# Will this change to a Trainium2 kernel pass its check?

The kernel runs 3 model parts in a row (ditl, mixerb, mamba370) on the 8 cores of one Trainium2 chip. It is written with Tile and Bass and kept as a source tree under src/, which a build step joins into one file. The check builds it, runs it in the instruction-level simulator with the race detector on, and compares the outputs with a reference. The source before the change passes.

## The change

~~~diff
--- a/src/common/setup.py
+++ b/src/common/setup.py
@@ -3,7 +3,7 @@
     ("one", [128, 128], F32), ("id32", [128, 128], F32), ("id", [128, 128], BF16), 
     ("ones", [128, 128], BF16), ("sel", [128, 48], BF16), ("fold32", [128, 32], F32),
     ("blk3", [128, 3, 32], F32), ("blk4", [128, 4, 32], F32), ("blkr", [128, 3, 32], F32), ("mhalf", [128, 4], F32),
-    ("zero", [128, 128], F32), ("mask32", [128, 128], F32), ("mask", [128, 128], BF16), ("junk", [128, 4], F32), ("epsr", [1, 132], F32),
+    ("zero", [128, 128], F32), ("mask32", [128, 128], F32), ("mask", [128, 128], BF16), ("junk", [128, 4], F32), ("heard", [128, 8, 4], F32), ("epsr", [1, 132], F32),
 ]
 def first(k, c):
     t, g, v, p0, d0 = k.t, k.pool, k.dve, c.pool, c.dve
--- a/src/ditl/attention.py
+++ b/src/ditl/attention.py
@@ -1,7 +1,7 @@
 from src.common import exchange
 from src.common.kit import ACT, ALU, AX, bf16, f32
-T_AT, A_AT = (1, 2, 4, 6), (3, 5, 7, 8)
-M_AT, C_AT, X_AT = (1, 2, 3, 4), (7, 8, 11, 12), (10, 14)
+T_AT, A_AT = (1, 2, 6, 8), (5, 7, 9, 10)
+M_AT, C_AT, X_AT = (1, 2, 3, 4), (5, 6, 11, 12), (10, 14)
 T_BANK = (4, 7)
 def scores(k, c, half):
     t, p = k.t, k.pe
@@ -15,7 +15,7 @@
     c.pe += 4
     c.scores = c.pe - 3
 def weigh(k, c, half, between, behind):
-    t, p, v, a0, d0 = k.t, k.pe, k.dve, c.act, c.dve
+    t, p, v, p0, a0, d0 = k.t, k.pe, k.dve, c.pe, c.act, c.dve
     g = lambda n: getattr(t, n + str(half))
     mx, sm, rc, mix, pr, pT = *(g(n) for n in ("mx", "sm", "rc", "mix")), t.pr, t.pT
     def maximum(u):
@@ -59,13 +59,14 @@
     for u in range(4):
         maximum(u)
         exponential(u)
-    c.act, c.dve = a0 + 4, d0 + 4
+    c.act = a0 + 4
+    behind(k, c)
+    transposed(0), transposed(1), copied(0), copied(1)
+    c.pe, c.dve = p0 + 2, d0 + 6
     between(k, c)
-    behind(k, c)
-    p0 = c.pe
-    copied(0), copied(1), normalized(0), copied(2), copied(3), normalized(1)
-    transposed(0), transposed(1), result(0), transposed(2), result(1), transposed(3), result(2), result(3)
-    c.pe, c.dve = p0 + 8, d0 + 14
+    normalized(0), copied(2), copied(3), normalized(1)
+    result(0), transposed(2), result(1), transposed(3), result(2), result(3)
+    c.pe, c.dve = p0 + 10, d0 + 14
     c.bank[0:4] = [(k.ACT, a0 + 1 + u) for u in range(4)]
     c.bank[4], c.bank[7], c.bank[6] = (k.DVE, d0 + C_AT[2]), (k.DVE, d0 + C_AT[3]), (k.DVE, d0 + 14)
 def prepare(k, c, half):
--- a/src/ditl/qkv.py
+++ b/src/ditl/qkv.py
@@ -30,18 +30,20 @@
     c.kT = a0 + 1
     c.bank[K] = (k.ACT, a0 + 1)
     query_bias(k, c, 1, p0 + 2)
-def values(k, c):
+def values(k, c, tiles):
     t, p = k.t, k.pe
-    p.wait_ge(*c.bank[V])
-    wait(k, p, cfg.L_WV)
-    wait(k, p, cfg.L_VB)
-    for tt in range(4):
+    if 0 in tiles:
+        p.wait_ge(*c.bank[V])
+        wait(k, p, cfg.L_WV)
+        wait(k, p, cfg.L_VB)
+    for tt in tiles:
         out = f32(k, V)[:, tt * 128:tt * 128 + 128]
         p.matmul(out, lhsT=t.ones[0:1, :], rhs=t.bv[:], start=tt == 0, stop=False)
         for kk in range(8):
             mm = p.matmul(out, lhsT=t.hT[:, kk, tt * 128:tt * 128 + 128], rhs=t.wv[:, kk, :], start=False, stop=kk == 7 and tt == 3)
-    mm.then_inc(k.PE, 1)
-    c.pe = c.values = c.pe + 1
+    if 3 in tiles:
+        mm.then_inc(k.PE, 1)
+        c.pe = c.values = c.pe + 1
 def copy_values(k, c):
     t = k.t
     k.act.wait_ge(k.PE, c.values)
--- a/src/schedule.py
+++ b/src/schedule.py
@@ -1,4 +1,4 @@
-from src.common import setup, stream, warm
+from src.common import exchange, setup, stream, warm
 from src.common.arena import end_of
 from src.common.exchange import ARRIVED, LEFT
 from src.common.kit import ALU, start_counts
@@ -17,7 +17,7 @@
 R3 = (end_of(R2), dplan.RESULT + mplan.WEIGHTS + bplan.WEIGHTS)
 RB = (R2[0], bplan.ACTS)
 REGIONS = [RA, RL, RT, RO, RF, R0, R1, RM, R2, R3, RB]
-ARRIVALS = ["modA", "modB", "mix1a", "mix1b", "mix0a", "mix0b", "h21", "h20", "rs1a", "rs1b", "rs0a", "rs0b", "y01", "y00",
+ARRIVALS = ["first", "modA", "modB", "mix1a", "mix1b", "mix0a", "mix0b", "h21", "h20", "rs1a", "rs1b", "rs0a", "rs0b", "y01", "y00",
             "th0", "th1", "c0a", "c0b", "c1a", "c1b", "xn0", "xn1", "xT", "ba", "bb", "y2"]
 GATES = ["modA", "mix1b", "h21", "th0"]
 def all_loads(k, pid):
@@ -47,7 +47,7 @@
     load(mcfg.SECOND, len(bundles), "th0")
     mamba(k, c, x)
     e = k.pool
-    for n in ("y01", "y00", "xn1", "y2"):
+    for n in ("first", "y01", "y00", "xn1", "y2"):
         e.wait_ge(getattr(k.X, n), ARRIVED)
     e.wait_ge(k.sent, c.sent)
     e.wait_ge(k.DVE, c.dve)
@@ -61,6 +61,7 @@
 def ditl_front(k, c):
     t = k.t
     setup.first(k, c)
+    exchange.gather_slots(k, c, t.heard[:], t.junk[:], "first")
     setup.rest(k, c)
     mod.silu_cond(k, c)
     norm1.stats_on_act(k, c, 0)
@@ -73,28 +74,28 @@
     k.dve.wait_ge(k.DVE, c.dve)
     mod.send(k, c, t.mineA, t.mA, t.vcolA[:, dcfg.BMA:dcfg.BMA + 2], 4, at, "modA")
     norm1.scale(k, c, 0, g - 1, ALU.add)
-    warm.spin(k, c, 2, 7)
+    warm.spin(k, c, 1, 7)
     norm1.scale(k, c, 1, g)
-    warm.spin(k, c, 2, 7)
+    warm.spin(k, c, 1, 7)
     norm1.stats(k, c, 3)
     norm1.scale(k, c, 2, g + 1)
-    warm.spin(k, c, 3, 7)
     norm1.scale(k, c, 3, g + 2)
     mod.columns(k, c, dcfg.L_VB, t.vrowB[:], t.vcolB[:, 0:22], 5)
     c.vcolB = c.dve
     warm.spin(k, c, 2, 7)
     norm1.modulate(k, c)
     qkv.keys_and_queries(k, c)
+    qkv.values(k, c, (0,))
     attention.scores(k, c, 1)
-    qkv.values(k, c)
-    mod.product(k, c, t.wmB, 4, dcfg.L_WMB, 4)
-    c.mod_read = c.pe
+    qkv.values(k, c, (1, 2, 3))
     attention.weigh(k, c, 1, second_modulation, qkv.copy_values)
 def second_modulation(k, c):
     t = k.t
-    mod.columns(k, c, dcfg.L_WMB, t.vrowB2[:], t.vcolB[:, 22:26], 7)
+    mod.product(k, c, t.wmB, 4, dcfg.L_WMB, 0)
+    c.mod_read = c.pe
+    mod.columns(k, c, dcfg.L_WMB, t.vrowB2[:], t.vcolB[:, 22:26], 1)
     k.dve.wait_ge(k.DVE, c.dve)
-    mod.send(k, c, t.mineB, t.mB, t.vcolB[:, dcfg.BMB:dcfg.BMB + 4], 4, c.mod_read, "modB")
+    mod.send(k, c, t.mineB, t.mB, t.vcolB[:, dcfg.BMB:dcfg.BMB + 4], 0, c.mod_read, "modB")
 def ditl_back(k, c):
     bfold.constants(k, c)
     warm.spin(k, c, 2, 5)
~~~

## Review

The diff rewrites the order in which weigh calls its nested functions and the constants T_AT, A_AT and C_AT; M_AT keeps its values. This read of src/ditl/attention.py asks what each nested function waits for, which counts each constant feeds, and which PSUM banks the scores, transposes and results occupy.

~~~text
$ cat -n src/ditl/attention.py | sed -n '1,80p'
1	from src.common import exchange
2	from src.common.kit import ACT, ALU, AX, bf16, f32
3	T_AT, A_AT = (1, 2, 4, 6), (3, 5, 7, 8)
4	M_AT, C_AT, X_AT = (1, 2, 3, 4), (7, 8, 11, 12), (10, 14)
5	T_BANK = (4, 7)
6	def scores(k, c, half):
7	    t, p = k.t, k.pe
8	    p.wait_ge(k.ACT, c.kT)
9	    p.wait_ge(k.DVE, c.qT)
10	    for u in range(4):
11	        i, hs = u // 2, slice(u % 2 * 64, u % 2 * 64 + 64)
12	        q0 = half * 256 + i * 128
13	        p.wait_ge(*c.bank[u])
14	        p.matmul(f32(k, u), lhsT=t.qT[hs, q0:q0 + 128], rhs=t.kT[hs, :], start=True, stop=True).then_inc(k.PE, 1)
15	    c.pe += 4
16	    c.scores = c.pe - 3
17	def weigh(k, c, half, between, behind):
18	    t, p, v, a0, d0 = k.t, k.pe, k.dve, c.act, c.dve
19	    g = lambda n: getattr(t, n + str(half))
20	    mx, sm, rc, mix, pr, pT = *(g(n) for n in ("mx", "sm", "rc", "mix")), t.pr, t.pT
21	    def maximum(u):
22	        v.wait_ge(k.PE, c.scores + u)
23	        v.tensor_reduce(mx[:, u:u + 1], f32(k, u), AX.X, ALU.max, negate=True).then_inc(k.DVE, 1)
24	    def exponential(u):
25	        k.act.wait_ge(k.DVE, d0 + M_AT[u])
26	        k.act.activation(pr[:, u, :], f32(k, u), ACT.Exp, bias=mx[:, u:u + 1], accum_out=sm[:, u:u + 1]).then_inc(k.ACT, 1)
27	    def transposed(u):
28	        p.wait_ge(k.ACT, a0 + 1 + u)
29	        p.wait_ge(*(c.bank[T_BANK[u]] if u < 2 else (k.DVE, d0 + C_AT[u - 2])))
30	        for kt in range(4):
31	            mm = p.transpose(bf16(k, T_BANK[u % 2])[:, kt * 128:kt * 128 + 128], pr[:, u, kt * 128:kt * 128 + 128], t.id[:])
32	        mm.then_inc(k.PE, 1)
33	    def copied(u):
34	        v.wait_ge(k.PE, p0 + T_AT[u])
35	        if u >= 2:
36	            v.wait_ge(k.PE, p0 + A_AT[u - 2])
37	        v.tensor_copy(pT[:, 0, u % 2].rearrange("p t c -> p (t c)"), bf16(k, T_BANK[u % 2], 512)).then_inc(k.DVE, 1)
38	    def result(u):
39	        if u == 0:
40	            p.wait_ge(k.ACT, c.val)
41	            p.wait_ge(*c.bank[6])
42	        p.wait_ge(k.DVE, d0 + C_AT[u])
43	        if u == 2:
44	            p.wait_ge(k.DVE, d0 + X_AT[0])
45	        hs = slice(u % 2 * 64, u % 2 * 64 + 64)
46	        for kt in range(4):
47	            mm = p.matmul(f32(k, 6)[:, u * 64:u * 64 + 64], lhsT=pT[:, 0, u % 2, kt, :], rhs=t.val[:, kt, hs], start=kt == 0, stop=kt == 3)
48	        mm.then_inc(k.PE, 1)
49	    def normalized(i):
50	        s = slice(2 * i, 2 * i + 2)
51	        v.wait_ge(k.ACT, a0 + 2 * i + 2)
52	        v.reciprocal(rc[:, s], sm[:, s]).then_inc(k.DVE, 1)
53	        v.wait_ge(k.DVE, d0 + X_AT[i] - 1)
54	        v.wait_ge(k.PE, p0 + A_AT[2 * i + 1])
55	        v.tensor_tensor(mix[:, i, :].rearrange("p (h e) -> p h e", h=2), f32(k, 6)[:, i * 128:i * 128 + 128].rearrange("p (h e) -> p h e", h=2),
56	                        rc[:, s].unsqueeze(2).to_broadcast([128, 2, 64]), ALU.mult).then_inc(k.DVE, 1)
57	        k.pool.wait_ge(k.DVE, d0 + X_AT[i])
58	        exchange.scatter_tile(k, c, g("mixR")[:, i, :], mix[:, i, :], f"mix{half}{'ab'[i]}")
59	    for u in range(4):
60	        maximum(u)
61	        exponential(u)
62	    c.act, c.dve = a0 + 4, d0 + 4
63	    between(k, c)
64	    behind(k, c)
65	    p0 = c.pe
66	    copied(0), copied(1), normalized(0), copied(2), copied(3), normalized(1)
67	    transposed(0), transposed(1), result(0), transposed(2), result(1), transposed(3), result(2), result(3)
68	    c.pe, c.dve = p0 + 8, d0 + 14
69	    c.bank[0:4] = [(k.ACT, a0 + 1 + u) for u in range(4)]
70	    c.bank[4], c.bank[7], c.bank[6] = (k.DVE, d0 + C_AT[2]), (k.DVE, d0 + C_AT[3]), (k.DVE, d0 + 14)
71	def prepare(k, c, half):
72	    t, p, v, a0, d0 = k.t, k.pe, k.dve, c.act, c.dve
73	    mx, sm = getattr(t, f"mx{half}"), getattr(t, f"sm{half}")
74	    k.pe.wait_ge(k.ACT, c.qT0)
75	    scores(k, c, half)
76	    for u in range(4):
77	        v.wait_ge(k.PE, c.scores + u)
78	        v.tensor_reduce(mx[:, u:u + 1], f32(k, u), AX.X, ALU.max, negate=True).then_inc(k.DVE, 1)
79	        k.act.wait_ge(k.DVE, d0 + 1 + u)
80	        k.act.activation(t.pr[:, u, :], f32(k, u), ACT.Exp, bias=mx[:, u:u + 1], accum_out=sm[:, u:u + 1]).then_inc(k.ACT, 1)
~~~

The lines show that copied waits on p0 + T_AT, and that weigh sets bank[0:4] to ACT counts only, after the call of between, which by the diff now uses banks 0 and 1. The diff's names product, columns, send and gather_slots lead on; where are they defined in src/, and where is gather_slots called?

~~~text
$ grep -rnE 'def (product|columns|send|gather_slots|scatter_tile|first|copy_values)\b|gather_slots\(|mod_read|attention\.|heard|c\.vcolB|query_bias' src
src/ditl/norm2.py:22:    exchange.gather_slots(k, c, g("h2")[:], g("h2T")[:].rearrange("p j s -> p (j s)"), f"h2{half}")
src/ditl/finish.py:20:def send(k, c, half):
src/ditl/qkv.py:5:def query_bias(k, c, half, at):
src/ditl/qkv.py:8:    k.dve.wait_ge(k.DVE, c.vcolB)
src/ditl/qkv.py:27:    k.act.wait_ge(k.DVE, c.vcolB)
src/ditl/qkv.py:32:    query_bias(k, c, 1, p0 + 2)
src/ditl/qkv.py:45:def copy_values(k, c):
src/ditl/modulation.py:22:def columns(k, c, load, src, dst, bank):
src/ditl/modulation.py:31:def product(k, c, w, n, load, bank):
src/ditl/modulation.py:40:def send(k, c, mine, every, bias, bank, at, name):
src/ditl/modulation.py:47:    exchange.gather_slots(k, c, every[:], mine[:], name)
src/ditl/modulation.py:54:    v.wait_ge(k.DVE, c.vcolB)
src/mixerb/channel_mlp.py:66:def send(k, c, b, out):
src/mixerb/fold.py:4:def columns(k, c, bank):
src/schedule.py:44:    k.sp.wait_ge(k.PE, c.mod_read)
src/schedule.py:84:    c.vcolB = c.dve
src/schedule.py:88:    attention.scores(k, c, 1)
src/schedule.py:91:    c.mod_read = c.pe
src/schedule.py:92:    attention.weigh(k, c, 1, second_modulation, qkv.copy_values)
src/schedule.py:97:    mod.send(k, c, t.mineB, t.mB, t.vcolB[:, dcfg.BMB:dcfg.BMB + 4], 4, c.mod_read, "modB")
src/schedule.py:113:    attention.prepare(k, c, 0)
src/schedule.py:119:    attention.transposes(k, c)
src/schedule.py:123:    attention.results(k, c, 0)
src/common/setup.py:8:def first(k, c):
src/common/exchange.py:5:def send(k, c, out, src, name, **pattern):
src/common/exchange.py:9:def scatter_tile(k, c, out, src, name):
src/common/exchange.py:13:def gather_slots(k, c, out, src, name):
src/mamba370/link.py:3:def product(k, c, bank, ready):
src/mamba370/decay.py:9:def columns(k, c):
src/mamba370/rms.py:27:    exchange.gather_slots(k, c, t.xT[:], t.yxs[:], "xT")
~~~

The grep placed product, columns and send in src/ditl/modulation.py, lines 22 to 47, and mod_read in src/schedule.py. This read asks which engine increments how many counts in product and columns, which banks they wait for, and what send waits for and reads now that bank 0 and bank 1 replace 4 and 7.

~~~text
$ cat -n src/ditl/modulation.py | sed -n '1,64p'
1	from src.common import exchange
2	from src.common.kit import ACT, ALU, bf16, f32
3	from src.common.stream import wait
4	from src.ditl import config as cfg
5	def silu_cond(k, c):
6	    t, p0, a0, d0 = k.t, c.pe, c.act, c.dve
7	    wait(k, k.pe, cfg.L_COND)
8	    k.pe.wait_ge(k.DVE, c.ident)
9	    k.pe.transpose(bf16(k, 5, 8), t.vrowA[:], t.id[:8, :8]).then_inc(k.PE, 1)
10	    k.dve.wait_ge(k.PE, p0 + 1)
11	    k.dve.tensor_copy(t.vcolA[:, 0:8], bf16(k, 5, 8)).then_inc(k.DVE, 1)
12	    cond = t.vcolA[:, cfg.COND:cfg.COND + 8]
13	    k.act.wait_ge(k.DVE, d0 + 1)
14	    k.act.activation(t.sg[:], cond, ACT.Tanh, scale=0.5).then_inc(k.ACT, 1)
15	    k.dve.wait_ge(k.ACT, a0 + 1)
16	    k.dve.tensor_scalar(t.sg[:], t.sg[:], 0.5, 0.5, ALU.mult, ALU.add).then_inc(k.DVE, 1)
17	    k.dve.wait_ge(k.DVE, d0 + 2)
18	    k.dve.tensor_tensor(t.sc[:], t.sg[:], cond, ALU.mult).then_inc(k.DVE, 1)
19	    c.pe, c.act, c.dve = p0 + 1, a0 + 1, d0 + 3
20	    c.sc = d0 + 3
21	    c.bank[5] = (k.DVE, d0 + 1)
22	def columns(k, c, load, src, dst, bank):
23	    n = src.shape[0]
24	    wait(k, k.pe, load)
25	    k.pe.wait_ge(*c.bank[bank])
26	    k.pe.transpose(bf16(k, bank, n), src, k.t.id[:n, :n]).then_inc(k.PE, 1)
27	    k.dve.wait_ge(k.PE, c.pe + 1)
28	    k.dve.tensor_copy(dst, bf16(k, bank, n)).then_inc(k.DVE, 1)
29	    c.pe, c.dve = c.pe + 1, c.dve + 1
30	    c.bank[bank] = (k.DVE, c.dve)
31	def product(k, c, w, n, load, bank):
32	    wait(k, k.pe, load)
33	    k.pe.wait_ge(k.DVE, c.sc)
34	    k.pe.wait_ge(*c.bank[bank])
35	    for m in range(n):
36	        for kk in range(8):
37	            mm = k.pe.matmul(f32(k, bank)[:, m:m + 1], lhsT=w[:, kk, m * 128:m * 128 + 128], rhs=k.t.sc[:, kk:kk + 1], start=kk == 0, stop=kk == 7)
38	    mm.then_inc(k.PE, 1)
39	    c.pe += 1
40	def send(k, c, mine, every, bias, bank, at, name):
41	    n = mine.shape[1]
42	    k.dve.wait_ge(k.PE, at)
43	    k.dve.tensor_tensor(mine[:], f32(k, bank, n), bias, ALU.add).then_inc(k.DVE, 1)
44	    c.dve += 1
45	    c.bank[bank] = (k.DVE, c.dve)
46	    k.pool.wait_ge(k.DVE, c.dve)
47	    exchange.gather_slots(k, c, every[:], mine[:], name)
48	GATE1, GATE1_BIAS, SCALE2, SHIFT2, GATE2, GATE2_BIAS = range(6)
49	def gathered(k, c):
50	    t, v, d0 = k.t, k.dve, c.dve
51	    mB = t.mB[:].rearrange("p r n -> p (r n)")
52	    at = lambda j: mB[:, j:j + 8]
53	    v.wait_ge(k.X.modB, exchange.ARRIVED)
54	    v.wait_ge(k.DVE, c.vcolB)
55	    v.tensor_copy(t.mcols[:, GATE1, :], at(cfg.GATE1)).then_inc(k.DVE, 1)
56	    v.tensor_tensor(t.mcols[:, GATE1_BIAS, :], at(cfg.GATE1), t.vcolB[:, cfg.BO:cfg.BO + 8], ALU.mult).then_inc(k.DVE, 1)
57	    v.tensor_scalar(t.mcols[:, SCALE2, :], at(cfg.SCALE2), 1.0, None, ALU.add).then_inc(k.DVE, 1)
58	    v.tensor_copy(t.mcols[:, SHIFT2, :], at(cfg.SHIFT2)).then_inc(k.DVE, 1)
59	    v.tensor_copy(t.mcols[:, GATE2, :], at(cfg.GATE2)).then_inc(k.DVE, 1)
60	    v.tensor_tensor(t.mcols[:, GATE2_BIAS, :], at(cfg.GATE2), t.vcolB[:, cfg.BDN:cfg.BDN + 8], ALU.mult).then_inc(k.DVE, 1)
61	    v.wait_ge(k.DVE, d0 + 6)
62	    v.tensor_copy(t.mhl[:, 0], t.mcols[:]).then_inc(k.DVE, 1)
63	    v.wait_ge(k.DVE, d0 + 7)
64	    v.tensor_tensor(t.mhl[:, 1], t.mcols[:], t.mhl[:, 0], ALU.subtract).then_inc(k.DVE, 1)
~~~

The grep placed exchange.gather_slots at src/common/exchange.py line 13, next to send at line 5, and the diff adds a call of it in ditl_front with junk as the source. This read asks what gather_slots waits for before it sends, on which queue, and which semaphores it increments on the sender and the receivers.

~~~text
$ cat -n src/common/exchange.py | sed -n '1,30p'
1	ARRIVED = LEFT = 16
2	ROWS = "R (S a) c -> S (R a) c"
3	SPREAD = "R (m a) c -> S (R a) m c"
4	SLOTS = "R p m -> S p R m"
5	def send(k, c, out, src, name, **pattern):
6	    local = getattr(k.L, name, None)
7	    c.sent += 16 * (local is None)
8	    k.pool.remote_dma_broadcast_einops(out, src, remote_sem=getattr(k.X, name), local_sem=local or k.sent, **pattern)
9	def scatter_tile(k, c, out, src, name):
10	    send(k, c, out, src, name, rearrange=ROWS)
11	def spread_rows(k, c, out, src, name):
12	    send(k, c, out, src, name, repeat=SPREAD, sizes={"a": 16})
13	def gather_slots(k, c, out, src, name):
14	    send(k, c, out, src, name, repeat=SLOTS)
~~~

The diff hunk of src/common/setup.py adds the tile heard beside junk, and a hunk of src/schedule.py puts the new exchange right after the existing call of setup.first; the grep placed first at line 8. This read asks which engine writes junk, and whether first or rest writes it.

~~~text
$ cat -n src/common/setup.py | sed -n '1,60p'
1	from src.common.kit import ALU, AX, BF16, F32
2	REGION = [
3	    ("one", [128, 128], F32), ("id32", [128, 128], F32), ("id", [128, 128], BF16), 
4	    ("ones", [128, 128], BF16), ("sel", [128, 48], BF16), ("fold32", [128, 32], F32),
5	    ("blk3", [128, 3, 32], F32), ("blk4", [128, 4, 32], F32), ("blkr", [128, 3, 32], F32), ("mhalf", [128, 4], F32),
6	    ("zero", [128, 128], F32), ("mask32", [128, 128], F32), ("mask", [128, 128], BF16), ("junk", [128, 4], F32), ("epsr", [1, 132], F32),
7	]
8	def first(k, c):
9	    t, g, v, p0, d0 = k.t, k.pool, k.dve, c.pool, c.dve
10	    g.memset(t.one[:], 1.0).then_inc(k.POOL, 1)
11	    g.wait_ge(k.POOL, p0 + 1)
12	    g.affine_select(t.id32[:], t.one[:], [[-1, 128]], ALU.is_equal, 0.0, base=0, channel_multiplier=1).then_inc(k.POOL, 1)
13	    g.memset(t.mhalf[:], -0.5).then_inc(k.POOL, 1)
14	    g.memset(t.zero[:], 0.0).then_inc(k.POOL, 1)
15	    g.wait_ge(k.POOL, p0 + 4)
16	    g.tensor_tensor(t.junk[:], t.one[:, :4], t.mhalf[:], ALU.pow).then_inc(k.POOL, 1)
17	    g.affine_select(t.mask32[:], t.zero[:], [[1, 128]], ALU.is_ge, -32768.0, base=0, channel_multiplier=-1).then_inc(k.POOL, 1)
18	    c.pool = c.masked32 = p0 + 6
19	    v.memset(t.ones[:], 1.0).then_inc(k.DVE, 1)
20	    v.wait_ge(k.POOL, p0 + 2)
21	    v.tensor_copy(t.id[:], t.id32[:]).then_inc(k.DVE, 1)
22	    c.dve = c.ident = d0 + 2
23	def rest(k, c):
24	    t, v, d0 = k.t, k.dve, c.dve
25	    v.memset(t.sel[:], 0.0).then_inc(k.DVE, 1)
26	    v.tensor_reduce(t.fold32[:], t.id32[:].rearrange("p (q b) -> p b q", b=32), AX.X, ALU.add).then_inc(k.DVE, 1)
27	    v.memset(t.epsr[:, 0:128], 1.0).then_inc(k.DVE, 1)
28	    for n, value in enumerate((0.0, 1e-6, 0.0)):
29	        v.memset(t.epsr[:, 128 + n:129 + n], value).then_inc(k.DVE, 1)
30	    v.wait_ge(k.DVE, d0 + 2)
31	    v.tensor_tensor(t.sel[:, 16:32], t.fold32[:, 0:16], t.fold32[:, 16:32], ALU.add).then_inc(k.DVE, 1)
32	    rows = t.fold32[:].unsqueeze(1)
33	    v.tensor_scalar(t.blk3[:], rows.to_broadcast([128, 3, 32]), 1.0 / 768, None, ALU.mult).then_inc(k.DVE, 1)
34	    v.tensor_scalar(t.blk4[:], rows.to_broadcast([128, 4, 32]), 1.0 / 1024, None, ALU.mult).then_inc(k.DVE, 1)
35	    v.tensor_scalar(t.blkr[:], rows.to_broadcast([128, 3, 32]), 1.0 / 1024, None, ALU.mult).then_inc(k.DVE, 1)
36	    v.wait_ge(k.DVE, d0 + 10)
37	    v.tensor_scalar(t.blkr[0:32], t.blkr[0:32], 2.0, None, ALU.mult).then_inc(k.DVE, 1)
38	    v.wait_ge(k.POOL, c.masked32)
39	    v.tensor_copy(t.mask[:], t.mask32[:]).then_inc(k.DVE, 1)
40	    c.dve = c.consts = d0 + 12
41	    v.memset(t.pick[:], 0.0).then_inc(k.DVE, 1)
42	    c.dve = c.blank = c.dve + 1
~~~

The diff alters ditl_front, second_modulation, ARRIVALS and the final wait list, all in src/schedule.py. This read asks what c.mod_read protects at line 44, and in what order emit calls the front and back phases.

~~~text
$ cat -n src/schedule.py | sed -n '1,80p'
1	from src.common import setup, stream, warm
2	from src.common.arena import end_of
3	from src.common.exchange import ARRIVED, LEFT
4	from src.common.kit import ALU, start_counts
5	from src.ditl import attention, config as dcfg, finish, mlp, modulation as mod, norm1, norm2, oproj, plan as dplan, qkv
6	from src.mamba370 import config as bcfg, conv, decay, fold as bfold, gate, link, mix, out as bout, plan as bplan, rms
7	from src.mixerb import channel_mlp, channel_norm, config as mcfg, fold as mfold, plan as mplan, token_mix, token_norm
8	RA = (0, dplan.MODULATION)
9	RL = (0, bplan.LATE)
10	RT = (6144, mplan.ROWS)
11	RO = (end_of(RA), dplan.OUT)
12	RF = (RO[0], bplan.FADES)
13	R0 = (end_of(RO), setup.REGION + dplan.WEIGHTS + dplan.SMALL)
14	R1 = (end_of(R0), dplan.EARLY)
15	RM = (end_of(R0), mplan.ACTS)
16	R2 = (max(end_of(R1), end_of(RM)), dplan.of_half(1) + dplan.of_half(0))
17	R3 = (end_of(R2), dplan.RESULT + mplan.WEIGHTS + bplan.WEIGHTS)
18	RB = (R2[0], bplan.ACTS)
19	REGIONS = [RA, RL, RT, RO, RF, R0, R1, RM, R2, R3, RB]
20	ARRIVALS = ["modA", "modB", "mix1a", "mix1b", "mix0a", "mix0b", "h21", "h20", "rs1a", "rs1b", "rs0a", "rs0b", "y01", "y00",
21	            "th0", "th1", "c0a", "c0b", "c1a", "c1b", "xn0", "xn1", "xT", "ba", "bb", "y2"]
22	GATES = ["modA", "mix1b", "h21", "th0"]
23	def all_loads(k, pid):
24	    block0, block1 = mcfg.loads(k)
25	    return dcfg.loads(k, pid) + block0 + bcfg.loads(k, pid) + block1
26	def emit(k):
27	    c = start_counts(k)
28	    c.wcu = [0, 0]
29	    t = k.t
30	    static = all_loads(k, 0)
31	    k.at = stream.table([len(b) for b in static])
32	    stream.issue(k, k.act, static, 0, dcfg.ON_ACT)
33	    pid = k.sp.partition_id()
34	    bundles = all_loads(k, pid)
35	    def load(first, last, behind):
36	        k.sp.wait_ge(getattr(k.L, behind), LEFT)
37	        stream.issue(k, k.sp, bundles, first, last)
38	    stream.issue(k, k.sp, bundles, dcfg.L_WMA, dcfg.L_WV)
39	    ditl_front(k, c)
40	    k.sp.wait_ge(k.DVE, c.ident)
41	    load(dcfg.L_WV, dcfg.L_WUP, "modA")
42	    load(dcfg.L_WUP, dcfg.END, "mix1b")
43	    ditl_back(k, c)
44	    k.sp.wait_ge(k.PE, c.mod_read)
45	    load(mcfg.FIRST, mcfg.SECOND, "h21")
46	    x = mixer(k, c)
47	    load(mcfg.SECOND, len(bundles), "th0")
48	    mamba(k, c, x)
49	    e = k.pool
50	    for n in ("y01", "y00", "xn1", "y2"):
51	        e.wait_ge(getattr(k.X, n), ARRIVED)
52	    e.wait_ge(k.sent, c.sent)
53	    e.wait_ge(k.DVE, c.dve)
54	    e.wait_ge(k.ACT, c.act)
55	    e.wait_ge(k.PE, c.pe)
56	    e.nop().then_inc(k.end, 1)
57	    stored = {"y0f1": "y01", "y0f0": "y00", "y1f": "xn1", "y2f": "y2"}
58	    done = {(getattr(k.X, x), ARRIVED): [getattr(t, n)[:]] for n, x in stored.items()}
59	    done[(k.end, 1)] = [getattr(t, n)[:] for n in vars(t) if n not in stored] + [k.banks[:]]
60	    return done
61	def ditl_front(k, c):
62	    t = k.t
63	    setup.first(k, c)
64	    setup.rest(k, c)
65	    mod.silu_cond(k, c)
66	    norm1.stats_on_act(k, c, 0)
67	    norm1.stats(k, c, 1)
68	    g = c.pool
69	    norm1.stats(k, c, 2)
70	    mod.product(k, c, t.wmA, 2, dcfg.L_WMA, 4)
71	    at = c.pe
72	    mod.columns(k, c, dcfg.L_WMA, t.vrowA2[:], t.vcolA[:, 8:10], 5)
73	    k.dve.wait_ge(k.DVE, c.dve)
74	    mod.send(k, c, t.mineA, t.mA, t.vcolA[:, dcfg.BMA:dcfg.BMA + 2], 4, at, "modA")
75	    norm1.scale(k, c, 0, g - 1, ALU.add)
76	    warm.spin(k, c, 2, 7)
77	    norm1.scale(k, c, 1, g)
78	    warm.spin(k, c, 2, 7)
79	    norm1.stats(k, c, 3)
80	    norm1.scale(k, c, 2, g + 1)
~~~

product and columns add one PE count each, columns and send one DVE count each, so p0 + 6 and d0 + 9 fit. exchange.send waits for nothing; junk is a Pool write reaching POOL p0+5. Open hazards: junk read unwaited, values in a scores bank, k.sent waits, arena growth. From junk, sent and V: who else uses them?

~~~text
$ grep -rnE 'junk|k\.sent|c\.sent|c\.masked32|\bV\b.*=|X = |ARRIVALS|def spin|end_of\(|LIMIT|bytes' src
src/ditl/qkv.py:4:K, V, Q = 4, 5, 6
src/ditl/qkv.py:50:    c.bank[V] = (k.ACT, c.act)
src/main.py:24:        k = kit.open_kit(tc, ins, t, banks, schedule.ARRIVALS, schedule.GATES)
src/main.py:25:        k.ld, k.sent, k.end = stream.open_ring(k), tc.alloc_semaphore("sent"), tc.alloc_semaphore("end")
src/schedule.py:11:RO = (end_of(RA), dplan.OUT)
src/schedule.py:13:R0 = (end_of(RO), setup.REGION + dplan.WEIGHTS + dplan.SMALL)
src/schedule.py:14:R1 = (end_of(R0), dplan.EARLY)
src/schedule.py:15:RM = (end_of(R0), mplan.ACTS)
src/schedule.py:16:R2 = (max(end_of(R1), end_of(RM)), dplan.of_half(1) + dplan.of_half(0))
src/schedule.py:17:R3 = (end_of(R2), dplan.RESULT + mplan.WEIGHTS + bplan.WEIGHTS)
src/schedule.py:20:ARRIVALS = ["modA", "modB", "mix1a", "mix1b", "mix0a", "mix0b", "h21", "h20", "rs1a", "rs1b", "rs0a", "rs0b", "y01", "y00",
src/schedule.py:52:    e.wait_ge(k.sent, c.sent)
src/common/warm.py:2:def spin(k, c, n, bank):
src/common/kit.py:4:ALU, ACT, AX = mybir.AluOpType, mybir.ActivationFunctionType, mybir.AxisListType
src/common/kit.py:11:    k.X = SimpleNamespace(**{n: tc.alloc_semaphore("x_" + n, fresh=True) for n in arrivals})
src/common/arena.py:5:ORIGIN, LIMIT = 16512, 229344
src/common/arena.py:12:def end_of(region):
src/common/arena.py:19:        assert ORIGIN + at + width(shape, dtype) <= LIMIT, name
src/common/arena.py:24:    with nc.sbuf_tensor("arena", [128, LIMIT - ORIGIN - 64], mybir.dt.uint8) as _, nc.psum_tensor("banks", [128, 8, 512], F32) as banks:
src/common/setup.py:6:    ("zero", [128, 128], F32), ("mask32", [128, 128], F32), ("mask", [128, 128], BF16), ("junk", [128, 4], F32), ("epsr", [1, 132], F32),
src/common/setup.py:16:    g.tensor_tensor(t.junk[:], t.one[:, :4], t.mhalf[:], ALU.pow).then_inc(k.POOL, 1)
src/common/setup.py:18:    c.pool = c.masked32 = p0 + 6
src/common/setup.py:38:    v.wait_ge(k.POOL, c.masked32)
src/common/exchange.py:7:    c.sent += 16 * (local is None)
src/common/exchange.py:8:    k.pool.remote_dma_broadcast_einops(out, src, remote_sem=getattr(k.X, name), local_sem=local or k.sent, **pattern)
~~~

V is bank 5, apart from the score banks 0 to 3; k.sent is waited for at schedule.py line 52 alone, and junk is written at setup.py line 16 and not mentioned again. From remote_dma_broadcast_einops in exchange.py: do the docs say whether such a read is ordered behind earlier writes of the same engine?

~~~text
$ grep -rnE 'remote_dma|same engine|program order|in order|own (writes|semaphore)|fresh|descriptor' docs
(library or docs, not printed)
~~~

The docs name an SDMA engine behind remote_dma and a Pool trigger, at line 319 of docs/trainium-docs/collectives.md, but the lines shown do not settle its order behind Pool writes. Where does lib define remote_dma_broadcast_einops, and does any line there state that order?

~~~text
$ grep -rnE 'def remote_dma|remote_dma.*(order|wait|race|write)|race_detect|same[- ]engine.*(order|race|wait|sync)|happens.before' lib/concourse
(library or docs, not printed)
~~~

The grep placed remote_dma_broadcast_einops at lib/concourse/bass.py line 811 and the race detector in race_detector.pyi, without stating the order. This read of bass.py around 811 asks whether the call makes the Pool engine wait for its own pending writes or states that the caller must order the source.

~~~text
$ cat -n lib/concourse/bass.py | sed -n '806,880p'
(library or docs, not printed)
~~~

Lines 811 to 846 of bass.py forward the arguments with no added wait and do not state the order. On the junk hazard: do the docs say whether instructions of one engine, or a DMA it triggers, must wait on a semaphore for that engine's own earlier writes?

~~~text
$ grep -rnE 'race detect|data race|RAW|own earlier|same-engine|drain|pipelined.*(semaphore|wait)|DMA.*(not wait|does not wait|asynchron)|asynchron.*DMA' docs
(library or docs, not printed)
~~~

The grep pointed to docs/trainium-docs/engines/04-gpsimd-engine.md lines 122 to 145: completion of Pool writes, and a race detector that reports an unwaited pair. This page covers Pool: does it exempt a later instruction, or a DMA trigger, that reads the unwaited Pool write to junk?

~~~text
$ cat -n docs/trainium-docs/engines/04-gpsimd-engine.md | sed -n '108,160p'
(library or docs, not printed)
~~~

The Pool page warns, for raw Bass, that one Pool instruction's completion does not delay the next: where an instruction reads partitions that a different Q7 core wrote in the Pool instruction just before, it asks for a semaphore wait between them, and says the race detector reports the pair without one. Lines 108 to 160 do not name remote DMA. The junk read stands unguarded; arena growth, the qkv.py body and warm.spin stay unread. Question for the run: does the detector report setup.py line 16 against the new gather?

## Verdict

1. The change adds gather_slots of junk into heard right after setup.first, splits values, and moves product into weigh, beside columns and send, which already ran there; the three now use banks 0 and 1.
2. Counts: product and columns add one PE count each, columns and send one DVE count each (modulation.py 28-29, 38-39, 43-44). The new T_AT, A_AT and C_AT and the unchanged X_AT fit: third transpose p0+6, second X d0+14.
3. Banks 0 and 1: transposed(0) and transposed(1) make PE wait for ACT a0+1 and a0+2 (attention.py 28) before product and columns write. Later, result(2) waits for DVE d0+11, past send's read at d0+8. This closes banks 0 and 1.
4. values uses bank 5 (qkv.py 4); scores use 0 to 3. This closes the bank overlap.
5. k.sent is waited for at schedule.py 52 alone, against the full c.sent. This closes k.sent.
6. Weightiest: setup.py 16 writes junk on Pool and reaches POOL p0+5. The last Pool wait before the gather is p0+4 (line 15). exchange.py 5-8 adds none; bass.py 811-846 forwards the arguments. Before the change nothing read junk. mod.send waits for DVE (modulation.py 46) before its gather. The Pool page (04-gpsimd-engine.md 133-145) asks, for raw Bass, for a semaphore wait where a Pool instruction reads partitions that a different Q7 core wrote in the Pool instruction just before; these lines do not say whether this holds for a remote DMA, but a data race is likely.
7. Open: arena room for heard (limit at arena.py 5, 19), warm.spin and the rest of qkv.py. These weigh less than step 6.

Forecast: data race.

## The check

~~~text
tile_stack_ditl_mixerb_mamba370.py: 37 modules, 1710 lines
E   concourse.bass_interp.WorkerRaceCondition: Worker process crashed during simulation: 1 (exit code 1), 2 (exit code 1), 3 (exit code 1), 4 (exit code 1), 5 (exit code 1), 6 (exit code 1), 7 (exit code 1), 8 (exit code 1)
E   Worker 1 raised bass_rust.RaceCondition: Single-core race (core 0)
E   READ(timed_kernel/junk_117) without proper synchronization with prior op WRITE(timed_kernel/junk_117) which is Pool instruction #10, but this READ is only synchronized with Pool instructions through #9.
E   Prior Instruction I-312 :  PL TensorTensor wait:S[count_pool]>=4 out=[dt.float32@timed_kernel/junk_117_set:[[4, 128], [1, 4]]] in=[dt.float32@timed_kernel/one_104_set:[[128, 128], [1, 4]], dt.float32@timed_kernel/mhalf_113_set:[[4, 128], [1, 4]]] op=AluOpType.pow  update:S[count_pool]++1 layer=timed_kernel
E   Current Instruction I-319 :  PL RemoteDMABroadcastHostgenTriggerAnt out=[dt.float32@timed_kernel/heard_118_set:[[32, 128], [1, 32]]] in=[dt.float32@timed_kernel/junk_117_set:[[4, 128], [1, 4]]] contiguous_bytes=16 remote_sem=105 remote_sem_name=x_first local_sem_update=SyncUpdate(sync_type='semaphore', id=150, ant_name='sent', update_mode='sem-add-imm', update_value=16, update_reg=None) src_stride_d=0 src_stride_i=262144 src_stride_j=0 dst_stride_s=16 dst_stride_i=262144 dst_stride_j=0 dim_i=128 dim_j=1 dst_shared=False cce=0 cce_dtype=0 replica_group_size=8 port_peer_only=False  layer=timed_kernel
E   Prior WRITE AP: PhysicalAccessPattern(ap=[[4, 128], [1, 4]], offset=0, dtype=dt.float32, dynamic_ap_info=None, memref='timed_kernel/junk_117', memsetref='timed_kernel/junk_117_set', shape_register=None, bass_ap=None)
E   Current READ AP: PhysicalAccessPattern(ap=[[4, 128], [1, 4]], offset=0, dtype=dt.float32, dynamic_ap_info=None, memref='timed_kernel/junk_117', memsetref='timed_kernel/junk_117_set', shape_register=None, bass_ap=None)
E   Shadow view of prior WRITE:20
E   Shadow view of current READ:20
E   Prior Instruction Traceback:
E     File "test_sim_stack_ditl_mixerb_mamba370.py", line 1161, in test_tile_stack_ditl_mixerb_mamba370
E       _rtest()
E     File "test_sim_stack_ditl_mixerb_mamba370.py", line 867, in test_tile_stack_ditl_mixerb_mamba370
E       _ret = tile_stack_ditl_mixerb_mamba370_kernel(tc, ins, outs)
E     File "src/main.py:28, in tile_stack_ditl_mixerb_mamba370_kernel
E       done.update(schedule__emit(k))
E     File "src/schedule.py:39, in schedule__emit
E       schedule__ditl_front(k, c)
E     File "src/schedule.py:63, in schedule__ditl_front
E       common_setup__first(k, c)
E     File "src/common/setup.py:16, in common_setup__first
E       g.tensor_tensor(t.junk[:], t.one[:, :4], t.mhalf[:], common_kit__ALU.pow).then_inc(k.POOL, 1)
E   Current Instruction Traceback:
E     File "test_sim_stack_ditl_mixerb_mamba370.py", line 1161, in test_tile_stack_ditl_mixerb_mamba370
E       _rtest()
E     File "test_sim_stack_ditl_mixerb_mamba370.py", line 867, in test_tile_stack_ditl_mixerb_mamba370
E       _ret = tile_stack_ditl_mixerb_mamba370_kernel(tc, ins, outs)
E     File "src/main.py:28, in tile_stack_ditl_mixerb_mamba370_kernel
E       done.update(schedule__emit(k))
E     File "src/schedule.py:39, in schedule__emit
E       schedule__ditl_front(k, c)
E     File "src/schedule.py:64, in schedule__ditl_front
E       common_exchange__gather_slots(k, c, t.heard[:], t.junk[:], "first")
E     File "src/common/exchange.py:14, in common_exchange__gather_slots
E       common_exchange__send(k, c, out, src, name, repeat=common_exchange__SLOTS)
E     File "src/common/exchange.py:8, in common_exchange__send
E       k.pool.remote_dma_broadcast_einops(out, src, remote_sem=getattr(k.X, name), local_sem=local or k.sent, **pattern)
E     File "concourse/bass.py", line 830, in remote_dma_broadcast_einops
E   caused by RuntimeError: in instruction I-319: OpDebugInfo(OpDebugInfoData { op_name: None, tensorizer_id: None, filename: Some("tile_stack_ditl_mixerb_mamba370.py"), lineno: Some(11), bass_funcname: Some("common_exchange__send"), kernel_name: Some("test_tile_stack_ditl_mixerb_mamba370:timed_kernel"), 
E   (The other workers' errors are in this exception's `raised`, and on stderr.)
1 failed
~~~

## Finding the cause

The detector does report it: I-319, the gather at schedule.py line 64, reads junk while the Pool wait covers instructions through 9 and the pow at setup.py line 16 is number 10. The count to wait for comes from c.pool. Who else waits on or advances the POOL count in src/?

~~~text
$ grep -rnE 'k\.POOL|c\.pool' src
src/ditl/norm1.py:16:    k.pool.tensor_tensor(t.rs[:, n:n + 1], t.ve[:, n:n + 1], t.mhalf[:, 0:1], ALU.pow).then_inc(k.POOL, 1)
src/ditl/norm1.py:17:    c.dve, c.pool = d0 + 4, c.pool + 1
src/ditl/norm1.py:30:    k.pool.tensor_tensor(t.rs[:, n:n + 1], t.ve[:, n:n + 1], t.mhalf[:, 0:1], ALU.pow).then_inc(k.POOL, 1)
src/ditl/norm1.py:31:    c.act, c.dve, c.pool = a0 + 2, d0 + 2, c.pool + 1
src/ditl/norm1.py:34:    v.wait_ge(k.POOL, at)
src/mixerb/channel_norm.py:5:    t, v, a0, d0, g0 = k.t, k.dve, c.act, c.dve, c.pool
src/mixerb/channel_norm.py:20:        k.pool.tensor_tensor(crs[:, i:i + 1], cve[:, i:i + 1], t.mhalf[:, 0:1], ALU.pow).then_inc(k.POOL, 1)
src/mixerb/channel_norm.py:22:        v.wait_ge(k.POOL, g0 + 1 + i)
src/mixerb/channel_norm.py:37:    c.act, c.dve, c.pool = a0 + 3, d0 + 15, g0 + 2
src/schedule.py:69:    g = c.pool
src/common/setup.py:9:    t, g, v, p0, d0 = k.t, k.pool, k.dve, c.pool, c.dve
src/common/setup.py:10:    g.memset(t.one[:], 1.0).then_inc(k.POOL, 1)
src/common/setup.py:11:    g.wait_ge(k.POOL, p0 + 1)
src/common/setup.py:12:    g.affine_select(t.id32[:], t.one[:], [[-1, 128]], ALU.is_equal, 0.0, base=0, channel_multiplier=1).then_inc(k.POOL, 1)
src/common/setup.py:13:    g.memset(t.mhalf[:], -0.5).then_inc(k.POOL, 1)
src/common/setup.py:14:    g.memset(t.zero[:], 0.0).then_inc(k.POOL, 1)
src/common/setup.py:15:    g.wait_ge(k.POOL, p0 + 4)
src/common/setup.py:16:    g.tensor_tensor(t.junk[:], t.one[:, :4], t.mhalf[:], ALU.pow).then_inc(k.POOL, 1)
src/common/setup.py:17:    g.affine_select(t.mask32[:], t.zero[:], [[1, 128]], ALU.is_ge, -32768.0, base=0, channel_multiplier=-1).then_inc(k.POOL, 1)
src/common/setup.py:18:    c.pool = c.masked32 = p0 + 6
src/common/setup.py:20:    v.wait_ge(k.POOL, p0 + 2)
src/common/setup.py:38:    v.wait_ge(k.POOL, c.masked32)
src/common/ownernorm.py:6:    k.pool.tensor_scalar(sums[:, 2:3], sums[:, 0:1], -1.0, None, ALU.mult).then_inc(k.POOL, 1)
src/common/ownernorm.py:7:    c.act, c.pool = c.act + 1, c.pool + 1
src/common/ownernorm.py:8:    c.squared = (c.act, c.pool)
src/common/ownernorm.py:15:    p.wait_ge(k.POOL, c.squared[1])
src/common/ownernorm.py:20:    k.pool.tensor_tensor(rs, var, k.t.mhalf[:n, 0:1], ALU.pow).then_inc(k.POOL, 1)
src/common/ownernorm.py:21:    c.dve, c.pe, c.pool = c.dve + 1, c.pe + 1, c.pool + 1
src/common/ownernorm.py:22:    c.rs[bank] = c.pool
src/common/ownernorm.py:27:    v.wait_ge(k.POOL, c.rs[bank])
src/mamba370/decay.py:58:    p.wait_ge(k.POOL, c.tri)
src/mamba370/rms.py:14:    k.pool.tensor_tensor(t.yrs[:], t.yms[:], t.mhalf[:96, 0:1], ALU.pow).then_inc(k.POOL, 1)
src/mamba370/rms.py:15:    v.wait_ge(k.POOL, c.pool + 1)
src/mamba370/rms.py:24:    c.pe, c.act, c.dve, c.pool = p0 + 2, a0 + 1, d0 + 3, c.pool + 1
src/mamba370/conv.py:15:    k.act.wait_ge(k.POOL, c.tri)
src/mamba370/conv.py:21:    k.dve.wait_ge(k.POOL, c.tri)
src/mamba370/fold.py:6:    g.memset(t.tri[:], 1.0).then_inc(k.POOL, 1)
src/mamba370/fold.py:7:    g.memset(t.uT[:], 0.0).then_inc(k.POOL, 1)
src/mamba370/fold.py:8:    g.wait_ge(k.POOL, c.pool + 1)
src/mamba370/fold.py:9:    g.affine_select(t.tri[:, 0:128], t.tri[:, 0:128], [[1, 128]], ALU.is_ge, 0.0, base=0, channel_multiplier=-1).then_inc(k.POOL, 1)
(44 lines in all)
~~~

In the lines printed, setup.first sets c.pool to p0+6 at line 18, right after junk at p0+5 and mask32 at p0+6, so a wait on c.pool covers junk. The question for the run: does this wait on Pool before the gather clear the race, and does anything stand behind it?

The detector names I-319, the remote DMA that reads junk as source of the gather into heard, called at src/schedule.py line 64. It is unordered with I-312, the pow at src/common/setup.py line 16, which writes junk as Pool instruction 10; the read is covered through number 9. The Pool wait before it, line 15, asks for p0+4, and the pow itself is what raises POOL to p0+5. Line 17 adds p0+6, and src/common/exchange.py line 8 issues the transfer with no wait. Being on the same engine does not order the DMA read behind the pow. The call that the change added in ditl_front set it off, since it made junk, written but never read before, a source without a wait on POOL that covers junk's write.

~~~diff
--- a/src/schedule.py
+++ b/src/schedule.py
@@ -61,6 +61,7 @@
 def ditl_front(k, c):
     t = k.t
     setup.first(k, c)
+    k.pool.wait_ge(k.POOL, c.pool)
     exchange.gather_slots(k, c, t.heard[:], t.junk[:], "first")
     setup.rest(k, c)
     mod.silu_cond(k, c)
~~~

The race on junk should go away, because Pool then waits for count p0+6, which includes the pow at p0+5, before the gather. The early gather, the split values and the moved modulation stay as the change made them. The kernel likely passes; warm.spin and the rest of qkv.py were not read, so a second fault is possible.

~~~text
tile_stack_ditl_mixerb_mamba370.py: 37 modules, 1711 lines
Relative error of output 0 in the simulator: 2.310e-03
Relative error of output 1 in the simulator: 5.169e-03
Relative error of output 2 in the simulator: 6.834e-03
1 passed
~~~

## Why

The change fails because the gather into heard, called in ditl_front in src/schedule.py, reads junk without a wait that covers junk's write. The pow at src/common/setup.py line 16 writes junk and raises POOL to p0+5, but the last Pool wait before the gather, line 15, asks for p0+4, and send in src/common/exchange.py adds none. The run of the changed kernel bears this out: RaceCondition names the read of junk as covered through Pool instruction 9, while the write is number 10. With one added wait on POOL for c.pool, which is p0+6, the check passed. In these runs the gather of junk failed behind a wait one count short of its source's write and held behind a wait that covers it, as mod.send's gather of mine has before and after the change.

Read before the verdict: src/ditl/attention.py:1-80, src/ditl/modulation.py:1-64, src/common/exchange.py:1-30, src/common/setup.py:1-60, src/schedule.py:1-80, lib/concourse/bass.py:806-880, docs/trainium-docs/engines/04-gpsimd-engine.md:108-160.
